# Will this change to a Trainium2 kernel pass its check?

The kernel runs 3 model parts in a row (starcoder3, gmlpb, pe) on the 8 cores of one Trainium2 chip. It is written with Tile and Bass and kept as a source tree under src/, which a build step joins into one file. The check builds it, runs it in the instruction-level simulator with the race detector on, and compares the outputs with a reference. The source before the change passes.

## The change

~~~diff
--- a/src/gmlpb/layer.py
+++ b/src/gmlpb/layer.py
@@ -1,7 +1,7 @@
 from src.common.exchange import meeting
 from src.common.order import section
 from src.common.root import Output
-from src.common.setup import turn_vectors, warm
+from src.common.setup import turn_vectors
 from src.gmlpb import features, loads, rows
 from src.gmlpb.config import ROWS, TILES
 from src.pe import layer as pe_layer
@@ -30,7 +30,6 @@
     late()
     features.values(k, b)
     k.rest.fill("gm_stats")
-    warm(k, 6, f"mix{b}")
     features.normalize(k, b)
     features.mix(k, b)
     features.output(k, b)
--- a/src/pe/layer.py
+++ b/src/pe/layer.py
@@ -8,10 +8,8 @@
 def early_loads(k):
     k.stream.send([loads.tables(k), loads.w_qkv(k), loads.weights(k, "o")])
 def late_loads(k):
+    k.stream.send([loads.weights(k, "up"), loads.weights(k, "down")])
     k.stream.send([loads.repeated(k, "pe_scales", ("ls_a", "ls_m")), loads.repeated(k, "pe_bias", ("b_o", "b_down"))])
-def last_loads(k):
-    k.stream.hold(["pe_recv2"])
-    k.stream.send([loads.weights(k, "up"), loads.weights(k, "down")])
 def send_parts(k, meet):
     for t in range(TILES):
         meet.scatter_rows(k.mem[f"pe_recv{t}"][:], k.mem[f"pe_part{t}"][:])
@@ -30,19 +28,18 @@
     for one in (*before, y1):
         one.write()
     k.rest.fill("pe_h")
+    late_loads(k)
     qkv.run(k)
     k.rest.fill("pe_qkv")
-    late_loads(k)
     recv = [m[f"pe_recv{t}"][:] for t in range(TILES)]
     high = [k.rest.output(range(2)), k.rest.output(range(2, 5))]
     with meeting(k, recv + [m["pe_h2"][:], high[0].all[:], *k.rest.buffers(range(3, 5))]) as meet:
         k.rest.send(meet, range(3, 5))
-        attend.run(k, k.rest.pieces(2))
+        attend.run(k, k.rest.pieces(3))
+        high[0].send(meet)
         send_parts(k, meet)
-        last_loads(k)
         owned.base(k, 0, lambda cols: m["gm_y"][0:48, :])
         k.rest.fill("pe_parts")
-        high[0].send(meet)
         with section(k, "pe_mid"):
             sums, turns = Ring([0, 1]), Ring([2, 3])
             ready = owned.collect_attention(k, sums)
--- a/src/schedule.py
+++ b/src/schedule.py
@@ -15,8 +15,8 @@
     k.stream, k.side_stream = Stream(k, "sp", k.sp, 12), Stream(k, "act", k.act, 5)
     with k.tc.manual_schedule():
         program(k)
-GAPS = {"upA": 2, "low": 3, "gm_norm": 1, "gm_h": 2, "gm_stats": 2, "gm_parts": 2}
-GAPS |= {"pe_h": 4, "pe_qkv": 2, "pe_parts": 3, "pe_h2": 5}
+GAPS = {"upA": 2, "low": 3, "gm_norm": 1, "gm_h": 3, "gm_stats": 2, "gm_parts": 2}
+GAPS |= {"pe_h": 4, "pe_qkv": 2, "pe_parts": 2, "pe_h2": 3}
 def program(k):
     k.rest = Rest(k, GAPS)
     setup.matrices(k)
--- a/src/starcoder3/layer.py
+++ b/src/starcoder3/layer.py
@@ -14,7 +14,7 @@
     k.stream.send([loads.rows(k)])
     k.side_stream.send([loads.affine(k), loads.vectors(k), loads.rotation(k), loads.bias_kv(k)])
     k.stream.send([load for g in range(4) for load in loads.w_kv(k, g)])
-    k.stream.send([loads.w_q(k, 0)])
+    k.stream.send([loads.w_q(k, g) for g in range(4)], max_dma_last_dim=768)
 def other_vectors(k):
     name, dmas = k.vec.loads(1, gm_loads.vectors(k) + pe_loads.vectors(k))
     dmas += k.vec.own_loads(1, gm_loads.own_vectors(k), GM_BLOCKS, GM_OWN)
@@ -26,8 +26,6 @@
         ln1.affine(k)
         ln1.run(k)
         ln1.send(k, meet)
-        k.stream.hold(["sc_h0"])
-        k.stream.send([loads.w_q(k, g) for g in range(1, 4)], max_dma_last_dim=768)
         kv.run(k)
         kv.send(k, meet)
         ln1.vectors(k)
~~~

## Review

The diff moves k.stream.send, drops two k.stream.hold calls, changes k.rest.pieces(2) to pieces(3) and edits GAPS. Where are the classes behind k.stream and k.rest defined, and where are hold, pieces, fill and output used across src?

~~~text
$ grep -rnE 'class (Stream|Rest|Output)|\.hold\(|def (hold|send|pieces|fill|output|buffers|meeting|section|warm)\b|rest\.(pieces|fill|output|buffers|send)|stream\.send|max_dma_last_dim' src
src/starcoder3/down.py:13:def send(k, meet, which, tiles):
src/starcoder3/layer.py:14:    k.stream.send([loads.rows(k)])
src/starcoder3/layer.py:15:    k.side_stream.send([loads.affine(k), loads.vectors(k), loads.rotation(k), loads.bias_kv(k)])
src/starcoder3/layer.py:16:    k.stream.send([load for g in range(4) for load in loads.w_kv(k, g)])
src/starcoder3/layer.py:17:    k.stream.send([loads.w_q(k, 0)])
src/starcoder3/layer.py:21:    k.stream.send([(name, dmas)] + gm_loads.biases(k))
src/starcoder3/layer.py:29:        k.stream.hold(["sc_h0"])
src/starcoder3/layer.py:30:        k.stream.send([loads.w_q(k, g) for g in range(1, 4)], max_dma_last_dim=768)
src/starcoder3/layer.py:35:    k.stream.hold(["sc_h3"])
src/starcoder3/layer.py:36:    k.stream.send(loads.residual(k))
src/starcoder3/layer.py:37:    k.stream.send([loads.w_o(k, h) for h in range(3)] + [loads.w_up(k, g) for g in range(4)])
src/starcoder3/layer.py:55:        k.stream.hold(["sc_recv2"])
src/starcoder3/layer.py:56:        k.stream.send([loads.w_down(k, b) for b in range(3)])
src/starcoder3/layer.py:78:    k.stream.hold(["sc_recv4"])
src/starcoder3/layer.py:79:    k.stream.send([loads.w_down(k, b) for b in range(3, UP_BLOCKS)])
src/starcoder3/layer.py:103:        k.rest.fill("upA")
src/starcoder3/layer.py:109:        k.rest.fill("low")
src/starcoder3/kv.py:28:def send(k, meet):
src/starcoder3/rest.py:7:class Rest:
src/starcoder3/rest.py:10:    def fill(self, gap):
src/starcoder3/rest.py:24:    def buffers(self, tiles):
src/starcoder3/rest.py:26:    def send(self, meet, tiles):
src/starcoder3/rest.py:41:    def pieces(self, n):
src/starcoder3/rest.py:45:    def output(self, tiles):
src/starcoder3/attend.py:34:    def pieces(self, i):
src/starcoder3/attend.py:46:def send(k, meet, tiles):
src/starcoder3/ln1.py:28:def send(k, meet):
src/starcoder3/residual.py:9:    k.pool.dma_start(out=x1[:], in_=row.to_broadcast([chunk.rows, WIDTH]), accum_op=OP.add, max_dma_last_dim=3072)
src/pe/layer.py:9:    k.stream.send([loads.tables(k), loads.w_qkv(k), loads.weights(k, "o")])
src/pe/layer.py:11:    k.stream.send([loads.repeated(k, "pe_scales", ("ls_a", "ls_m")), loads.repeated(k, "pe_bias", ("b_o", "b_down"))])
src/pe/layer.py:13:    k.stream.hold(["pe_recv2"])
src/pe/layer.py:14:    k.stream.send([loads.weights(k, "up"), loads.weights(k, "down")])
src/pe/layer.py:32:    k.rest.fill("pe_h")
src/pe/layer.py:34:    k.rest.fill("pe_qkv")
src/pe/layer.py:37:    high = [k.rest.output(range(2)), k.rest.output(range(2, 5))]
src/pe/layer.py:38:    with meeting(k, recv + [m["pe_h2"][:], high[0].all[:], *k.rest.buffers(range(3, 5))]) as meet:
src/pe/layer.py:39:        k.rest.send(meet, range(3, 5))
src/pe/layer.py:40:        attend.run(k, k.rest.pieces(2))
src/pe/layer.py:44:        k.rest.fill("pe_parts")
src/pe/layer.py:54:        k.rest.fill("pe_h2")
(60 lines in all)
~~~

The grep put Rest at src/starcoder3/rest.py:7 with fill at 10, send at 26, pieces at 41 and output at 45; it did not show the class Stream. How does Rest consume its work per gap, what happens if pieces(3) and the smaller GAPS leave a tile unfinished, and what does high[0].send require to be already issued?

~~~text
$ cat -n src/starcoder3/rest.py | sed -n '1,75p'
1	from src.common.order import Ring, section
2	from src.common.parts import Parts
3	from src.common.root import Output
4	from src.starcoder3 import down
5	from src.starcoder3.config import A, B, COLS, TILES
6	PIECES = COLS - 1
7	class Rest:
8	    def __init__(self, k, gaps):
9	        self.k, self.gaps, self.made, self.sent, self.summed, self.turn = k, gaps, 0, 0, 0, 0
10	    def fill(self, gap):
11	        n = self.gaps[gap]
12	        if not n:
13	            return
14	        k, groups = self.k, range(self.made, min(self.made + n, PIECES * TILES))
15	        if not groups:
16	            return self.sums(n)
17	        self.turn += 1
18	        with section(k, f"sc_rest{self.turn}"):
19	            parts = Parts(k, Ring([6, 7]), ("act",))
20	            for g in groups:
21	                down.group(k, parts, g // PIECES, 1 + g % PIECES)
22	            parts.banks.over(k)
23	        self.made = groups.stop
24	    def buffers(self, tiles):
25	        return [self.k.mem[f"sc_high_recv{t}"][:] for t in tiles]
26	    def send(self, meet, tiles):
27	        assert tiles.stop * PIECES <= self.made
28	        down.send(self.k, meet, "high", tiles)
29	        self.sent = tiles.stop
30	    def sums(self, n):
31	        k, last = self.k, PIECES if self.sent < TILES else 2 * PIECES
32	        steps = range(self.summed, min(self.summed + n, last))
33	        if not steps or self.sent < A.n:
34	            return
35	        with section(k, f"sc_sums{self.summed}"):
36	            banks = Ring([6, 7])
37	            for i in steps:
38	                down.high_rows(k, (A, B)[i // PIECES], 1 + i % PIECES, banks)
39	            banks.over(k)
40	        self.summed = steps.stop
41	    def pieces(self, n):
42	        steps = range(self.summed, self.summed + n)
43	        self.summed = steps.stop
44	        return [lambda banks, i=i: down.high_rows(self.k, (A, B)[i // PIECES], 1 + i % PIECES, banks) for i in steps]
45	    def output(self, tiles):
46	        k = self.k
47	        chunk = A if tiles.start < B.first else B
48	        def rows(t):
49	            first = 16 * (t - chunk.first)
50	            return k.mem[f"sc_x1{chunk.name}"][first : first + 16, :]
51	        out = k.outs[0][128 * tiles.start : 128 * tiles.stop, 512:]
52	        return Output(k, f"y0_high{tiles.start}", rows, 512 * COLS, out, tiles, 512)
~~~

The grep listed the uses of fill, pieces and output in src/pe/layer.py but not the whole order of that layer. What is the full order of early_loads, late_loads, the fills, attend.run, send_parts and high[0].send before the change, and what runs after line 44?

~~~text
$ cat -n src/pe/layer.py | sed -n '1,75p'
1	from src.common.exchange import meeting
2	from src.common.order import Ring, section
3	from src.common.parts import Parts
4	from src.common.root import LastOutput, Output
5	from src.gmlpb import rows
6	from src.pe import attend, enter, loads, mlp, owned, qkv
7	from src.pe.config import COLS, TILES
8	def early_loads(k):
9	    k.stream.send([loads.tables(k), loads.w_qkv(k), loads.weights(k, "o")])
10	def late_loads(k):
11	    k.stream.send([loads.repeated(k, "pe_scales", ("ls_a", "ls_m")), loads.repeated(k, "pe_bias", ("b_o", "b_down"))])
12	def last_loads(k):
13	    k.stream.hold(["pe_recv2"])
14	    k.stream.send([loads.weights(k, "up"), loads.weights(k, "down")])
15	def send_parts(k, meet):
16	    for t in range(TILES):
17	        meet.scatter_rows(k.mem[f"pe_recv{t}"][:], k.mem[f"pe_part{t}"][:])
18	def run(k, before):
19	    m = k.mem
20	    y1 = Output(k, "y1", lambda t: m["gm_y"][16 * t : 16 * t + 16, :], 512, k.outs[1][:, :], range(4))
21	    halves = [m[f"pe_out{j}"] for j in range(COLS)]
22	    y2 = LastOutput(k, halves, lambda t, cols: m[f"pe_y{cols.start // 512}"][16 * t : 16 * t + 16, :], k.outs[2], range(TILES))
23	    with meeting(k, [m["pe_h"][:], y1.all[:]]) as meet:
24	        rows.collect(k, 1, "gm_y")
25	        enter.stats(k)
26	        enter.norm(k)
27	        meet.gather_turned(m["pe_h"][:], m["pe_h_own"])
28	        y1.send(meet)
29	    enter.tables(k)
30	    for one in (*before, y1):
31	        one.write()
32	    k.rest.fill("pe_h")
33	    qkv.run(k)
34	    k.rest.fill("pe_qkv")
35	    late_loads(k)
36	    recv = [m[f"pe_recv{t}"][:] for t in range(TILES)]
37	    high = [k.rest.output(range(2)), k.rest.output(range(2, 5))]
38	    with meeting(k, recv + [m["pe_h2"][:], high[0].all[:], *k.rest.buffers(range(3, 5))]) as meet:
39	        k.rest.send(meet, range(3, 5))
40	        attend.run(k, k.rest.pieces(2))
41	        send_parts(k, meet)
42	        last_loads(k)
43	        owned.base(k, 0, lambda cols: m["gm_y"][0:48, :])
44	        k.rest.fill("pe_parts")
45	        high[0].send(meet)
46	        with section(k, "pe_mid"):
47	            sums, turns = Ring([0, 1]), Ring([2, 3])
48	            ready = owned.collect_attention(k, sums)
49	            owned.norm(k, ready, turns)
50	            sums.over(k)
51	            turns.over(k)
52	        meet.gather_turned(m["pe_h2"][:], m["pe_h2_own"])
53	        owned.base(k, 1, lambda cols: m["pe_x4"][:, cols])
54	        k.rest.fill("pe_h2")
55	    with meeting(k, recv + [high[1].all[:]] + [half[:] for half in halves]) as meet:
56	        high[1].send(meet)
57	        with section(k, "pe_mlp"):
58	            banks, parts = Ring([0, 1, 2, 3]), Parts(k, Ring([4, 5, 6, 7]))
59	            ready = mlp.up(k, banks)
60	            mlp.down(k, parts, ready[-1])
61	            banks.over(k)
62	            parts.banks.over(k)
63	        send_parts(k, meet)
64	        for one in high:
65	            one.write()
66	        for j in range(COLS):
67	            with section(k, f"pe_end{j}"):
68	                k.over(owned.collect_piece(k, 1, j, m[f"pe_y{j}"][:], Ring([j])), f"pe_y{j}")
69	            y2.send(meet, j)
70	    for j in range(COLS):
71	        y2.write(j)
~~~

The printed part of the grep did not show where the class of k.stream lies, although src/schedule.py in the diff builds it with Stream(k, "sp", k.sp, 12). Which lines define Stream and place the memory of pe_w and sc_w weights and of pe_recv2 and sc_h0?

~~~text
$ grep -rnE 'class Stream|import .*Stream|pe_recv|pe_part|pe_h2|sc_h0|pe_up|pe_down|pe_w|sc_wq|sc_w_q|w_q\b|pe_bias|pe_scales' src
src/starcoder3/layer.py:17:    k.stream.send([loads.w_q(k, 0)])
src/starcoder3/layer.py:29:        k.stream.hold(["sc_h0"])
src/starcoder3/layer.py:30:        k.stream.send([loads.w_q(k, g) for g in range(1, 4)], max_dma_last_dim=768)
src/starcoder3/q.py:10:        w = m[f"sc_wq{kt // 6}"][:, kt % 6, P * head : P * head + P]
src/starcoder3/plan.py:41:        at(f"sc_wq{g}", [128, 6, 384], BF16, RE + 4608 * g, ("start", "sc_q"))
src/starcoder3/loads.py:25:def w_q(k, g):
src/starcoder3/loads.py:26:    return whole(k, f"sc_wq{g}", tiles(k.ins["starcoder3_w_q"])[:, 6 * g : 6 * g + 6, :])
src/pe/owned.py:10:        bias = m["pe_bias"][:, which, :]
src/pe/owned.py:11:        k.DVE.mark(k.dve.tensor_tensor(bias, bias, m["pe_scales"][:, which, :], OP.mult))
src/pe/owned.py:15:            k.DVE.mark(k.dve.tensor_tensor(m["pe_x4"][:, cols], before(cols), m["pe_bias"][:, which, cols], OP.add))
src/pe/owned.py:18:    psum, summed = add_parts(k, bank, [m[f"pe_recv{t}"][:, cols] for t in range(TILES)], ROWS, [])
src/pe/owned.py:21:    banks.free(k.DVE.mark(k.dve.tensor_tensor(t, psum, m["pe_scales"][:, which, cols], OP.mult)))
src/pe/owned.py:33:        own, blocks = m["pe_h2_own"][:, 4 * g : 4 * g + 4, :], range(4 * g, 4 * g + 4)
src/pe/owned.py:37:    k.over(list(last.values()), "pe_h2_own")
src/pe/layer.py:11:    k.stream.send([loads.repeated(k, "pe_scales", ("ls_a", "ls_m")), loads.repeated(k, "pe_bias", ("b_o", "b_down"))])
src/pe/layer.py:13:    k.stream.hold(["pe_recv2"])
src/pe/layer.py:17:        meet.scatter_rows(k.mem[f"pe_recv{t}"][:], k.mem[f"pe_part{t}"][:])
src/pe/layer.py:36:    recv = [m[f"pe_recv{t}"][:] for t in range(TILES)]
src/pe/layer.py:38:    with meeting(k, recv + [m["pe_h2"][:], high[0].all[:], *k.rest.buffers(range(3, 5))]) as meet:
src/pe/layer.py:44:        k.rest.fill("pe_parts")
src/pe/layer.py:52:        meet.gather_turned(m["pe_h2"][:], m["pe_h2_own"])
src/pe/layer.py:54:        k.rest.fill("pe_h2")
src/pe/mlp.py:10:            moving, w = natural(m["pe_h2"][:, :, kt, :], 0, TILES), m["pe_wup"][:, kt, P * block : P * block + P]
src/pe/mlp.py:23:            pairs = [(m["pe_hid"][:, b, P * t : P * t + P], m["pe_wdown"][:, b, cols]) for b in range(UP_BLOCKS)]
src/pe/mlp.py:24:            parts.group(f"pe_part{t}", m[f"pe_part{t}"][:, cols], pairs, ready)
src/pe/plan.py:6:    at("pe_wqkv", [128, KT, 384], BF16, RC, ("gm_1", "pe_in"))
src/pe/plan.py:7:    at("pe_wo", [128, 1, WIDTH], BF16, RC + 2 * SLOT, ("gm_1", "pe_att"))
src/pe/plan.py:8:    at("pe_wup", [128, KT, 512], BF16, RE + 8192, ("pe_in", "pe_mlp"))
src/pe/plan.py:9:    at("pe_wdown", [128, UP_BLOCKS, WIDTH], BF16, RF, ("pe_in", "pe_mlp"))
src/pe/plan.py:10:    at("pe_scales", [ROWS, 2, WIDTH], BF16, RF + 8192, ("pe_att", "pe_mlp"))
src/pe/plan.py:11:    at("pe_bias", [ROWS, 2, WIDTH], BF16, RF + 12288, ("pe_att", "pe_mlp"))
src/pe/plan.py:18:    at("pe_h2_own", [128, KT, ROWS], BF16, places["h2own"] + 1792, ("pe_mid", "pe_mid"))
src/pe/plan.py:20:    at("pe_h2", [128, 8, KT, ROWS], BF16, RA + 6144, ("pe_mid", "pe_mlp"))
src/pe/plan.py:33:        at(f"pe_part{t}", [128, WIDTH], BF16, RA + 12800 + 2048 * t, ("pe_att", "pe_mlp"))
src/pe/plan.py:34:        at(f"pe_recv{t}", [128, WIDTH], BF16, RA + 18944 + 2048 * t, ("pe_att", "pe_mlp"))
src/pe/loads.py:12:    out = k.mem["pe_wqkv"]
src/pe/loads.py:13:    return "pe_wqkv", [(out[:, :, P * i : P * i + P], tiles(k.ins[f"pe_w_{name}"])) for i, name in enumerate("qkv")]
src/pe/loads.py:15:    return f"pe_w{name}", [(k.mem[f"pe_w{name}"][:], tiles(k.ins[f"pe_w_{name}"]))]
src/pe/attend.py:27:        pairs = [(m["pe_mix"][:, P * t : P * t + P], m["pe_wo"][:, 0, cols])]
src/pe/attend.py:28:        parts.group(f"pe_part{t}", m[f"pe_part{t}"][:, cols], pairs, mixed[t])
(51 lines in all)
~~~

The grep answered placement but not where Stream lies: pe_wup is at RE plus 8192, pe_wdown at RF, pe_scales and pe_bias at RF plus 8192 and 12288 with first stage pe_att, while the moved late_loads precedes qkv.run. Which tiles in src/pe/plan.py share those bytes and when do stages begin?

~~~text
$ cat -n src/pe/plan.py | sed -n '1,60p'
1	from src.common.kern import BF16, F32
2	from src.pe.config import COLS, KT, ROWS, TILES, TOKENS, UP_BLOCKS, WIDTH
3	from src.starcoder3.plan import RA, RC, RD, RE, RF, SLOT
4	def place(k, places):
5	    at, s = k.mem.place, places["att"]
6	    at("pe_wqkv", [128, KT, 384], BF16, RC, ("gm_1", "pe_in"))
7	    at("pe_wo", [128, 1, WIDTH], BF16, RC + 2 * SLOT, ("gm_1", "pe_att"))
8	    at("pe_wup", [128, KT, 512], BF16, RE + 8192, ("pe_in", "pe_mlp"))
9	    at("pe_wdown", [128, UP_BLOCKS, WIDTH], BF16, RF, ("pe_in", "pe_mlp"))
10	    at("pe_scales", [ROWS, 2, WIDTH], BF16, RF + 8192, ("pe_att", "pe_mlp"))
11	    at("pe_bias", [ROWS, 2, WIDTH], BF16, RF + 12288, ("pe_att", "pe_mlp"))
12	    at("pe_rot_raw", [128, 2, TILES, 32], BF16, RC + 2 * SLOT + 4096, ("gm_1", "pe_in"))
13	    at("pe_rot_wide", [128, 2, TILES, 128], BF16, RC + 2 * SLOT + 4480, ("gm_1", "pe_in"))
14	    at("pe_cos", [128, TOKENS], BF16, RC + 4 * SLOT, ("gm_1", "pe_in"))
15	    at("pe_sin", [128, TOKENS], BF16, RC + 4 * SLOT + 1024, ("gm_1", "pe_in"))
16	    at("pe_n", [ROWS, 512], BF16, places["h2own"], ("pe_in", "pe_in"))
17	    at("pe_h_own", [128, KT, ROWS], BF16, places["h2own"] + 1024, ("pe_in", "pe_in"))
18	    at("pe_h2_own", [128, KT, ROWS], BF16, places["h2own"] + 1792, ("pe_mid", "pe_mid"))
19	    at("pe_h", [128, 8, KT, ROWS], BF16, RA, ("pe_in", "pe_in"))
20	    at("pe_h2", [128, 8, KT, ROWS], BF16, RA + 6144, ("pe_mid", "pe_mlp"))
21	    at("pe_q", [128, TOKENS], BF16, s, ("pe_in", "pe_att"))
22	    at("pe_k", [128, TOKENS], BF16, s + 768, ("pe_in", "pe_att"))
23	    at("pe_v", [128, TILES, 128], BF16, s + 1536, ("pe_in", "pe_att"))
24	    for i in range(3):
25	        at(f"pe_raw{i}", [128, TOKENS], BF16, s + 7680 + 768 * i, ("pe_in", "pe_in"))
26	        at(f"pe_p{i}", [128, TOKENS], BF16, s + 7680 + 768 * i, ("pe_att", "pe_att"))
27	        at(f"pe_pT{i}", [128, TOKENS], BF16, s + 9984 + 768 * i, ("pe_att", "pe_att"))
28	    for i in range(4):
29	        turn = s + 9984 + 768 * i if i < 3 else places["mix"] + 768
30	        at(f"pe_turn{i}", [128, TOKENS], BF16, turn, ("pe_in", "pe_in"))
31	    at("pe_mix", [128, TOKENS], BF16, places["mix"], ("pe_att", "pe_att"))
32	    for t in range(TILES):
33	        at(f"pe_part{t}", [128, WIDTH], BF16, RA + 12800 + 2048 * t, ("pe_att", "pe_mlp"))
34	        at(f"pe_recv{t}", [128, WIDTH], BF16, RA + 18944 + 2048 * t, ("pe_att", "pe_mlp"))
35	    at("pe_x4", [ROWS, WIDTH], F32, RA + 25088, ("pe_mid", "pe_mlp"))
36	    at("pe_t", [ROWS, WIDTH], F32, RD + 25600, ("pe_mid", "pe_mlp"))
37	    at("pe_n2", [ROWS, WIDTH], BF16, RD + 29696, ("pe_mid", "pe_mid"))
38	    at("pe_hid", [128, UP_BLOCKS, TOKENS], BF16, places["mix"] + 768, ("pe_mlp", "pe_mlp"))
39	    for j in range(COLS):
40	        at(f"pe_y{j}", [ROWS, 512], BF16, RD + 31744 + 1024 * j, ("pe_mlp", "end"))
41	        at(f"pe_out{j}", [128, TILES, 512], BF16, RA + 3072 * j, ("pe_mlp", "end"))
42	    assert COLS == 2
~~~

src/pe/plan.py showed no earlier owner of those bytes; lines 8 to 11 use RE and RF from src/starcoder3/plan.py, which the earlier grep also gave for sc_wq at line 41. Which tiles there and at which stages cover RE plus 8192, RF plus 8192 and RE plus 4608 times g?

~~~text
$ cat -n src/starcoder3/plan.py | sed -n '1,76p'
1	from src.common.kern import BF16, F32
2	from src.starcoder3.config import A, B, CHUNKS, COLS, GROUPS, HALF, HEADS, KT, ROWS, TILES, TOKENS, UP_BLOCKS, WIDTH
3	SLOT = 6144
4	RA, RB, RC, RD, RE, RF, S = 0, 31232, 61952, 92672, 129536, 147968, 166400
5	def place(k, s):
6	    at = k.mem.place
7	    weights(at)
8	    first_norm(at)
9	    for i, c in enumerate(CHUNKS):
10	        at(f"sc_x1{c.name}", [c.rows, WIDTH], BF16, s + 6144 * i, ("start", "end"))
11	    s += 12288
12	    at("sc_bias_kv", [1, 512], BF16, s, ("start", "sc_kv"))
13	    places = {"bias0": s, "att": s + 4096, "mix": s + 16640, "h2own": s + 20480, "end": s + 24320}
14	    attention(at, places)
15	    for h in range(2):
16	        at(f"sc_h2A_own{h}", [128, HALF, A.rows], BF16, places["bias0"] + 2048 + 768 * h, ("sc_collectA", "sc_upA"))
17	        own = places["end"] + 3200 if h else places["h2own"] + 2560
18	        at(f"sc_h2B_own{h}", [128, HALF, B.rows], BF16, own, ("sc_collectA", "sc_upA"))
19	        at(f"sc_h2A{h}", [128, 8, HALF, A.rows], BF16, RA + 6400 * h, ("sc_collectA", "sc_upA"))
20	        at(f"sc_h2B{h}", [128, 8, HALF, B.rows], BF16, RA + 12800 + 9216 * h, ("sc_collectA", "sc_upB"))
21	    at("sc_hidA", [128, UP_BLOCKS, 256], BF16, places["att"], ("sc_upA", "gm_1"))
22	    at("sc_hidB", [128, UP_BLOCKS, 384], BF16, places["att"] + 3072, ("sc_upA", "pe_in"))
23	    at("sc_n2A", [A.rows, WIDTH], BF16, RB, ("sc_collectA", "sc_collectA"))
24	    at("sc_n2B", [48, WIDTH], BF16, RB + SLOT, ("sc_collectA", "sc_upA"))
25	    for t in range(TILES):
26	        at(f"sc_part{t}", [128, WIDTH], BF16, RB + SLOT * t, ("sc_att", "sc_att" if t < 2 else "sc_collectA"))
27	        at(f"sc_recv{t}", [128, WIDTH], BF16, RC + SLOT * t, ("sc_att", "sc_collectA"))
28	        at(f"sc_low_part{t}", [128, 512], BF16, RB + SLOT * t, ("sc_upB", "gm_0"))
29	        at(f"sc_low_recv{t}", [128, 512], BF16, RC + SLOT * t, ("sc_upA", "gm_0"))
30	        at(f"sc_high_part{t}", [128, 512 * (COLS - 1)], BF16, RB + SLOT * t + 1024, ("gm_0", "pe_in"))
31	        at(f"sc_high_recv{t}", [128, 512 * (COLS - 1)], BF16, RD + 5120 * t, ("gm_0", "end"))
32	    at("sc_affine", [128, 4, KT], F32, places["end"] + 2560, ("start", "sc_upA"))
33	    at("vec_rows1", [128, 128], BF16, places["end"] + 2944, ("start", "sc_upA"))
34	    at("sc_affine_raw", [128, 4, KT], BF16, RC + 4 * SLOT + 1280, ("start", "sc_ln1"))
35	    at("sc_y0", [ROWS, 512], BF16, places["end"], ("gm_0", "end"))
36	    return places
37	def weights(at):
38	    for g in range(4):
39	        at(f"sc_wk{g}", [128, 6, 256], BF16, RB + SLOT * g, ("start", "sc_kv"))
40	        at(f"sc_wv{g}", [128, 6, 256], BF16, RB + SLOT * g + 3072, ("start", "sc_kv"))
41	        at(f"sc_wq{g}", [128, 6, 384], BF16, RE + 4608 * g, ("start", "sc_q"))
42	        at(f"sc_wup{g}", [128, 6, 768], BF16, RD + 9216 * g, ("start", "sc_upB"))
43	    for h in range(HEADS):
44	        at(f"sc_wo{h}", [128, WIDTH], BF16, RF + SLOT * h, ("start", "sc_collectA"))
45	    for b in range(UP_BLOCKS):
46	        base, first = (RE, "sc_att") if b < 3 else (RF, "sc_upA")
47	        at(f"sc_wdown{b}", [128, WIDTH], BF16, base + SLOT * (b % 3), (first, "gm_1"))
48	def first_norm(at):
49	    at("sc_x", [ROWS, WIDTH], BF16, RC, ("start", "sc_ln1"))
50	    at("sc_n", [ROWS, WIDTH], BF16, RC + SLOT, ("start", "sc_ln1"))
51	    own, all_ = RC + 2 * SLOT, RA
52	    for g, n in enumerate(GROUPS):
53	        at(f"sc_h_own{g}", [128, n, ROWS], BF16, own, ("start", "sc_kv"))
54	        at(f"sc_h{g}", [128, 8, n, ROWS], BF16, all_ + 256 * (g == 3), ("start", "sc_q"))
55	        own, all_ = own + 160 * n, all_ + 1280 * n
56	    at("sc_k_rows", [ROWS, 256], BF16, RC + 2 * SLOT + 3840, ("start", "sc_kv"))
57	    at("sc_k_dup", [128, 8, ROWS], BF16, RC + 2 * SLOT + 4352, ("start", "sc_kv"))
58	    at("sc_v_dup", [ROWS, 8, 128], BF16, RC + 3 * SLOT, ("start", "sc_kv"))
59	    at("sc_rot_raw", [128, 2, TILES, 64], BF16, RC + 3 * SLOT + 2048, ("start", "sc_ln1"))
60	    at("vec_rows0", [128, 128], BF16, RC + 3 * SLOT + 4608, ("start", "sc_q"))
61	    at("sc_k_raw", [128, 8, ROWS], BF16, RC + 4 * SLOT, ("start", "sc_q"))
62	def attention(at, places):
63	    s = places["att"]
64	    at("sc_q", [128, HEADS, TOKENS], BF16, s, ("sc_q", "sc_att"))
65	    at("sc_kT", [128, TOKENS], BF16, s + 3840, ("sc_q", "sc_att"))
66	    at("sc_v", [128, TILES, 128], BF16, s + 5120, ("sc_kv", "sc_att"))
67	    for i in range(3):
68	        at(f"sc_p{i}", [128, 512], BF16, s + 6400 + 1024 * i, ("sc_att", "sc_att"))
69	        at(f"sc_pT{i}", [128, 512], BF16, s + 9472 + 1024 * i, ("sc_att", "sc_att"))
70	        at(f"sc_raw{i}", [128, 384], BF16, s + 6400 + 768 * i, ("sc_q", "sc_q"))
71	    for i in range(4):
72	        at(f"sc_turn{i}", [128, 384], BF16, s + 8704 + 768 * i, ("sc_q", "sc_q"))
73	    at("sc_mix", [128, HEADS, TOKENS], BF16, places["mix"], ("sc_att", "sc_collectA"))
74	    at("sc_cos", [128, TOKENS], BF16, places["h2own"], ("start", "sc_q"))
75	    at("sc_sin", [128, TOKENS], BF16, places["h2own"] + 1280, ("start", "sc_q"))
~~~

src/starcoder3/plan.py showed sc_wdown at RE and RF until gm_1, overlapping pe_wup, pe_wdown, pe_scales and pe_bias; sc_wq at RE starts at stage start. Open hazards are those overwrites, the lost holds on the sp queue, the GAPS sums, and warm. Where do Stream and warm, other RE or RF tenants, high_rows and the rest callers lie?

~~~text
$ grep -rnE 'class Stream|def (warm|hold|send|high_rows|meeting|place|over)\b|\bR[EF]\b.*\(|[ (]hold\(|rest\.send|rest\.fill|class Output|Chunk\(|^(GM_|TILES|BLOCKS|COLS|A|B)\b.*=' src
src/starcoder3/down.py:13:def send(k, meet, which, tiles):
src/starcoder3/down.py:23:def high_rows(k, chunk, j, banks):
src/starcoder3/config.py:6:TILES, WINDOW_TILES = 5, 4
src/starcoder3/config.py:10:COLS = WIDTH // 512
src/starcoder3/config.py:19:A, B = Chunk("A", 0, 2), Chunk("B", 2, 3)
src/starcoder3/layer.py:103:        k.rest.fill("upA")
src/starcoder3/layer.py:109:        k.rest.fill("low")
src/starcoder3/kv.py:28:def send(k, meet):
src/starcoder3/plan.py:5:def place(k, s):
src/starcoder3/plan.py:41:        at(f"sc_wq{g}", [128, 6, 384], BF16, RE + 4608 * g, ("start", "sc_q"))
src/starcoder3/plan.py:44:        at(f"sc_wo{h}", [128, WIDTH], BF16, RF + SLOT * h, ("start", "sc_collectA"))
src/starcoder3/plan.py:46:        base, first = (RE, "sc_att") if b < 3 else (RF, "sc_upA")
src/starcoder3/rest.py:26:    def send(self, meet, tiles):
src/starcoder3/attend.py:46:def send(k, meet, tiles):
src/starcoder3/ln1.py:28:def send(k, meet):
src/pe/config.py:8:COLS = WIDTH // 512
src/pe/layer.py:32:    k.rest.fill("pe_h")
src/pe/layer.py:34:    k.rest.fill("pe_qkv")
src/pe/layer.py:39:        k.rest.send(meet, range(3, 5))
src/pe/layer.py:44:        k.rest.fill("pe_parts")
src/pe/layer.py:54:        k.rest.fill("pe_h2")
src/pe/plan.py:4:def place(k, places):
src/pe/plan.py:8:    at("pe_wup", [128, KT, 512], BF16, RE + 8192, ("pe_in", "pe_mlp"))
src/pe/plan.py:9:    at("pe_wdown", [128, UP_BLOCKS, WIDTH], BF16, RF, ("pe_in", "pe_mlp"))
src/pe/plan.py:10:    at("pe_scales", [ROWS, 2, WIDTH], BF16, RF + 8192, ("pe_att", "pe_mlp"))
src/pe/plan.py:11:    at("pe_bias", [ROWS, 2, WIDTH], BF16, RF + 12288, ("pe_att", "pe_mlp"))
src/common/kern.py:25:    def over(self, points, *names):
src/common/arena.py:17:    def place(self, name, shape, dtype, offset, life):
src/common/stream.py:1:class Stream:
src/common/stream.py:6:    def hold(self, names):
src/common/stream.py:13:    def send(self, loads, **how):
src/common/order.py:28:    def over(self, k):
src/common/setup.py:6:def place(k, offset):
src/common/setup.py:40:def warm(k, n, name, bank=7):
src/common/root.py:2:class Output:
src/common/root.py:6:    def send(self, meet):
src/common/root.py:15:    def send(self, meet, i):
src/common/attention.py:52:    def over(self):
src/common/exchange.py:36:def meeting(k, outs, stream=None, n=None):
src/gmlpb/config.py:6:BLOCKS = ((0, 128), (128, 64))
(47 lines in all)
~~~

The grep put Stream at src/common/stream.py:1 with hold at 6 and send at 13, warm at src/common/setup.py:40, and showed no RE or RF tenant beyond the two plans. What do hold and send wait on, how are overwritten bytes guarded, and how does the slot count of 12 bound the loads in flight?

~~~text
$ cat -n src/common/stream.py | sed -n '1,40p'
1	class Stream:
2	    def __init__(self, k, name, engine, depth):
3	        self.k, self.name, self.engine, self.turn = k, name, engine, 0
4	        self.held = k.tc.alloc_semaphore(f"{name}_held")
5	        self.ring = [k.tc.alloc_semaphore(f"{name}{i}") for i in range(depth)]
6	    def hold(self, names):
7	        done = {}
8	        with self.k.tc.tile_critical(name=f"{self.name}_hold{self.turn}", done=done):
9	            tensors = [self.k.mem[x][:] for x in names]
10	            self.engine.keepalive_nop([self.engine.lower_ap(x) for x in tensors])
11	            self.engine.nop().then_inc(self.held, 1)
12	            done[(self.held, 1)] = tensors
13	    def send(self, loads, **how):
14	        assert len(loads) <= len(self.ring)
15	        done = {}
16	        with self.k.tc.tile_critical(name=f"{self.name}_{self.turn}", done=done):
17	            for name, dmas, *sources in loads:
18	                sem = self.ring[self.turn % len(self.ring)]
19	                self.turn += 1
20	                for out, in_ in dmas:
21	                    self.engine.dma_start(out=out, in_=in_, **how).then_inc(sem, 16)
22	                done[(sem, 16 * len(dmas))] = [self.k.mem[x][:] for x in (name, *sources)]
~~~

src/common/stream.py showed that send reuses ring semaphores and targets 16 per dma, while hold makes sp touch named tensors. How many sp loads precede w_q?

~~~text
$ cat -n src/starcoder3/layer.py | sed -n '1,80p'
1	from src.common.exchange import meeting
2	from src.common.order import Ring, section
3	from src.common.parts import Parts
4	from src.common.setup import warm
5	from src.gmlpb import layer as gm_layer
6	from src.gmlpb import loads as gm_loads
7	from src.gmlpb import positions as gm_positions
8	from src.gmlpb.config import BLOCKS as GM_BLOCKS
9	from src.gmlpb.config import OWN as GM_OWN
10	from src.pe import loads as pe_loads
11	from src.starcoder3 import attend, down, kv, ln1, loads, q, residual, up
12	from src.starcoder3.config import A, B, COLS, TILES, UP_BLOCKS
13	def first_loads(k):
14	    k.stream.send([loads.rows(k)])
15	    k.side_stream.send([loads.affine(k), loads.vectors(k), loads.rotation(k), loads.bias_kv(k)])
16	    k.stream.send([load for g in range(4) for load in loads.w_kv(k, g)])
17	    k.stream.send([loads.w_q(k, 0)])
18	def other_vectors(k):
19	    name, dmas = k.vec.loads(1, gm_loads.vectors(k) + pe_loads.vectors(k))
20	    dmas += k.vec.own_loads(1, gm_loads.own_vectors(k), GM_BLOCKS, GM_OWN)
21	    k.stream.send([(name, dmas)] + gm_loads.biases(k))
22	def queries(k):
23	    m = k.mem
24	    with meeting(k, [m[f"sc_h{g}"][:] for g in range(4)] + [m["sc_k_raw"][:], m["sc_v"][:]]) as meet:
25	        warm(k, 34, "start")
26	        ln1.affine(k)
27	        ln1.run(k)
28	        ln1.send(k, meet)
29	        k.stream.hold(["sc_h0"])
30	        k.stream.send([loads.w_q(k, g) for g in range(1, 4)], max_dma_last_dim=768)
31	        kv.run(k)
32	        kv.send(k, meet)
33	        ln1.vectors(k)
34	        ln1.tables(k)
35	    k.stream.hold(["sc_h3"])
36	    k.stream.send(loads.residual(k))
37	    k.stream.send([loads.w_o(k, h) for h in range(3)] + [loads.w_up(k, g) for g in range(4)])
38	    other_vectors(k)
39	    for c in (A, B):
40	        residual.add_bias(k, c, "b_o")
41	    q.run(k)
42	def attention(k):
43	    m, woven = k.mem, attend.Woven(k)
44	    outs = [m[f"sc_recv{t}"][:] for t in range(TILES)] + [m[f"sc_h2{c.name}{half}"][:] for c in (A, B) for half in range(2)]
45	    with meeting(k, outs) as meet:
46	        woven.run("sc_att0", 11)
47	        attend.send(k, meet, [0, 1])
48	        def sum_piece(mixed, j):
49	            residual.collect_piece(k, A, j, woven.banks)
50	        woven.run("sc_att1", 2)
51	        woven.extra = [lambda mixed, j=j: sum_piece(mixed, j) for j in range(COLS)]
52	        woven.parts.evacuate_by(("act",))
53	        woven.run("sc_att2", 1)
54	        attend.send(k, meet, [2])
55	        k.stream.hold(["sc_recv2"])
56	        k.stream.send([loads.w_down(k, b) for b in range(3)])
57	        woven.run("sc_att3", 2)
58	        residual.norm(k, A)
59	        woven.run("sc_att4", 1)
60	        parts = Parts(k, Ring([6, 7]), ("act",))
61	        def last_pieces(half):
62	            attend.project(k, parts, TILES - 1, half)
63	            parts.banks.over(k)
64	        residual.turn_and_send(k, A, meet, [1, 2, 3], last_pieces)
65	        with section(k, "sc_att5"):
66	            for j in range(2, COLS):
67	                attend.project(k, parts, TILES - 1, j)
68	            parts.banks.over(k)
69	        attend.send(k, meet, range(3, TILES))
70	        residual.add_bias(k, A, "b_down")
71	        gm_layer.vectors(k)
72	        up.blocks(k, A, 0)
73	        sum_b(k)
74	        up.blocks(k, A, 1, range(2))
75	        residual.turn_and_send(k, B, meet, [0, 1, 6, 7])
76	        up.blocks(k, A, 1, range(2, UP_BLOCKS))
77	        residual.add_bias(k, B, "b_down")
78	    k.stream.hold(["sc_recv4"])
79	    k.stream.send([loads.w_down(k, b) for b in range(3, UP_BLOCKS)])
80	    gm_layer.weights(k)
~~~

src/starcoder3/layer.py showed one rows load, the w_kv loads, then w_q 0 ahead of hold sc_h0, and w_q 1 to 3 after it; the lines after 80 were not printed. With the hold gone, src/common/stream.py line 18 may reuse a semaphore early. What do the docs say of tile_critical, done semaphores and their reuse?

~~~text
$ grep -rnE 'tile_critical|done\[|done=|done dict|same semaphore|reus.*semaphore|semaphore.*reus' docs
(library or docs, not printed)
~~~

The docs grep pointed to programming-models/02-tile.md lines 118 to 160, where values in done count from section entry and sections may share a semaphore. Whether an earlier increment still in flight on a shared semaphore is waited for at entry remains open for w_q 3. What do those lines say of entry waits and earlier increments?

~~~text
$ cat -n docs/trainium-docs/programming-models/02-tile.md | sed -n '116,175p'
(library or docs, not printed)
~~~

Tile's page showed that, for a semaphore listed in done=, an increment by the section's own core is held back until the count of the section before it is full (increments from other cores are excepted), which closes ring reuse across sections. Still open are how often gm_h fills run, where tiles 0 to 2 are sent, whether attend emits three pieces, and what the exchange waits on. Which src lines show these?

~~~text
$ grep -rnE 'rest\.(send|fill)\(|\bpieces\b|\bextra\b|gm_layer\.run|wait_inc|sems\b|high_recv|for b in range\(len\(|BLOCKS\)\)' src
src/starcoder3/down.py:26:    received = [m[f"sc_high_recv{t}"][:, 512 * (j - 1) : 512 * j] for t in chunk.tiles]
src/starcoder3/layer.py:51:        woven.extra = [lambda mixed, j=j: sum_piece(mixed, j) for j in range(COLS)]
src/starcoder3/layer.py:76:        up.blocks(k, A, 1, range(2, UP_BLOCKS))
src/starcoder3/layer.py:103:        k.rest.fill("upA")
src/starcoder3/layer.py:109:        k.rest.fill("low")
src/starcoder3/plan.py:31:        at(f"sc_high_recv{t}", [128, 512 * (COLS - 1)], BF16, RD + 5120 * t, ("gm_0", "end"))
src/starcoder3/rest.py:25:        return [self.k.mem[f"sc_high_recv{t}"][:] for t in tiles]
src/starcoder3/rest.py:41:    def pieces(self, n):
src/starcoder3/up.py:18:def blocks(k, chunk, half, which=range(UP_BLOCKS)):
src/starcoder3/attend.py:27:        self.k, self.extra = k, []
src/starcoder3/attend.py:33:        self.it = weave(k, self.att, steps, HEADS, self.mixed_out, self.pieces)
src/starcoder3/attend.py:34:    def pieces(self, i):
src/starcoder3/attend.py:40:        return work + [self.extra.pop(0) for _ in range(min(2, len(self.extra)))]
src/starcoder3/ln1.py:14:        scaled = center_scale(k, n[:], m["sc_x"][:], m["small"][:, 48:50], None, pieces=2)
src/starcoder3/residual.py:26:    return center_scale(k, n[:], x1[:], mv, None, pieces=3)
src/starcoder3/residual.py:35:def turn_and_send(k, chunk, meet, free, pieces=lambda half: None):
src/starcoder3/residual.py:40:            pieces(half)
src/pe/owned.py:30:    scaled = center_scale(k, m["pe_n2"][:], m["pe_x4"][:], mv, rstd, pieces=2)
src/pe/layer.py:32:    k.rest.fill("pe_h")
src/pe/layer.py:34:    k.rest.fill("pe_qkv")
src/pe/layer.py:39:        k.rest.send(meet, range(3, 5))
src/pe/layer.py:40:        attend.run(k, k.rest.pieces(2))
src/pe/layer.py:44:        k.rest.fill("pe_parts")
src/pe/layer.py:54:        k.rest.fill("pe_h2")
src/pe/attend.py:20:def run(k, extra):
src/pe/attend.py:29:    def pieces(i):
src/pe/attend.py:31:        others = [lambda mixed, work=extra.pop(0): work(banks)] if extra else []
src/pe/attend.py:37:        mixed = yield from weave(k, att, steps, HEADS, mixed_out, pieces)
src/pe/attend.py:39:            for piece in pieces(i):
src/schedule.py:27:    low = gm_layer.run(k)
src/common/norm_rows.py:17:def center_scale(k, out, x, mv, ready, pieces=1):
src/common/norm_rows.py:20:    n = width // pieces
src/common/norm_rows.py:22:    for i in range(pieces):
src/common/weave.py:2:def weave(k, att, steps, heads, mixed_out, pieces, act_turns=lambda i: i % 3 == 2):
src/common/weave.py:5:        work = list(pieces(i))
src/common/root.py:7:        pieces = [(lambda r, i=i: self.all[i, r], self.rows(t)) for i, t in enumerate(self.tiles)]
src/common/root.py:8:        meet.to_root(self.all[:], pieces)
src/common/root.py:18:        pieces = [(lambda r, t=t: buffer[16 * r : 16 * r + 16, t, :], self.rows(t, cols)) for t in self.tiles]
src/common/root.py:19:        meet.to_root(buffer[:], pieces)
src/common/collect.py:5:def add_parts(k, bank, received, rows, extra):
(54 lines in all)
~~~

The grep showed that src/pe/attend.py takes at most one extra per pieces call (line 31), that a loop at line 39 calls pieces as well, and that high_rows reads sc_high_recv (down.py line 26); it did not print the gmlpb fills, the sends of tiles 0 to 2, or the exchange's waits. What does the check return for the changed kernel?

## Verdict

1. The change loads sc_wq1 to sc_wq3 without hold sc_h0, loads the pe weights after fill pe_h, rebalances GAPS and drops warm.
2. Ring reuse: stream.py line 18 cycles 12 semaphores. Tile's page says that an increment of a semaphore listed in done=, made by the section's own core, is held back until the count of the section before it is full, so reuse across sections should not mix counts. Closed.
3. sc_wq lies at RE from stage start (starcoder3/plan.py line 41); no earlier tenant was seen.
4. pe_wup and pe_wdown overwrite sc_wdown at RE and RF. The weight loads are traced right after fill pe_h, so the aim is that every down.group call is traced by the end of pe_h. PIECES * TILES is 5 * 5 = 25. If each gm gap fills for both blocks, upA 2, low 3, twice (1 + 3 + 2 + 2) and pe_h 4 give 25, exactly enough. The old assert at rest.py line 27 agrees: 5 + 14 + 4 + 2 = 25. The gmlpb calls were not printed; likely closed. This risk weighs most.
5. Sums: pe_qkv 2 and pieces 3 finish the five A steps before high[0].send; pe_parts 2 and pe_h2 3 finish the five B steps. This needs tiles 0 to 2 sent earlier, likely as rest.send starts at 3. attend.py lines 31 and 39 likely take three pieces; the number of calls is unread, open.
6. Exchange waits are unread, open; the old B sums also ran inside that meeting, so a cycle is unlikely. Removing warm likely changes only timing.

Forecast: passes.

## The check

~~~text
tile_stack_starcoder3_gmlpb_pe.py: 50 modules, 1772 lines
Relative error of output 0 in the simulator: 5.283e-03
Relative error of output 1 in the simulator: 7.853e-03
Relative error of output 2 in the simulator: 8.303e-03
1 passed
~~~

## What the pass rests on

The check passed with relative errors of 5.283e-03, 7.853e-03 and 8.303e-03, which does not show why. The safety likely rests on late_loads following fill pe_h, because pe_wup and pe_wdown overlie sc_wdown. Which sc_wdown blocks does down.group read from src/starcoder3/down.py for each group, and in what columns?

~~~text
$ cat -n src/starcoder3/down.py | sed -n '1,40p'
1	from src.common.collect import add_parts, shifted
2	from src.common.kern import OP
3	from src.starcoder3.config import A, B, CHUNKS, COLS, P, ROWS, UP_BLOCKS
4	def group(k, parts, t, j, ready=None):
5	    m, chunk = k.mem, A if t < B.first else B
6	    hid, at = m[f"sc_hid{chunk.name}"], P * (t - chunk.first)
7	    pairs = [(hid[:, b, at : at + P], m[f"sc_wdown{b}"][:, 512 * j : 512 * j + 512]) for b in range(UP_BLOCKS)]
8	    if j == 0:
9	        parts.group(f"sc_low_part{t}", m[f"sc_low_part{t}"][:], pairs, ready)
10	    else:
11	        out = m[f"sc_high_part{t}"][:, 512 * (j - 1) : 512 * j]
12	        parts.group(f"sc_high_part{t}", out, pairs, ready)
13	def send(k, meet, which, tiles):
14	    for t in tiles:
15	        meet.scatter_rows(k.mem[f"sc_{which}_recv{t}"][:], k.mem[f"sc_{which}_part{t}"][:])
16	def low_rows(k, bank):
17	    m, cols = k.mem, slice(0, 512)
18	    received = [m[f"sc_low_recv{t}"][:] for t in range(5)]
19	    residual = [(shifted(k, c.rows, 16 * c.first, ROWS), m[f"sc_x1{c.name}"][:, cols]) for c in CHUNKS]
20	    psum, summed = add_parts(k, bank, received, ROWS, residual)
21	    k.DVE.wait(summed)
22	    return k.DVE.mark(k.dve.tensor_copy(m["sc_y0"][:], psum))
23	def high_rows(k, chunk, j, banks):
24	    m, rows, cols, bank = k.mem, chunk.rows, slice(512 * j, 512 * j + 512), banks.take(k.PE)
25	    x1 = m[f"sc_x1{chunk.name}"]
26	    received = [m[f"sc_high_recv{t}"][:, 512 * (j - 1) : 512 * j] for t in chunk.tiles]
27	    psum, summed = add_parts(k, bank, received, rows, [])
28	    k.DVE.wait(summed)
29	    point = k.DVE.mark(k.dve.tensor_tensor(x1[:, cols], psum, x1[:, cols], OP.add))
30	    banks.free(point)
31	    return point
32	assert COLS == 6
~~~

The grep left open how often the gm gaps are filled and where tiles 0 to 2 are sent, since those gmlpb lines lay beyond the printed ones. Which lines in src/gmlpb call rest.fill and rest.send, and under which loop over blocks do they stand?

~~~text
$ grep -rnE 'rest\.(send|fill|buffers)|for b|def ' src/gmlpb/layer.py
9:def vectors(k):
12:def weights(k):
13:    for b in range(2):
16:def buffers(k, b):
19:def block(k, b, x, meet, late):
22:    k.rest.fill("gm_norm")
26:    k.rest.fill("gm_h")
32:    k.rest.fill("gm_stats")
38:    k.rest.fill("gm_parts")
39:def run(k):
42:    outs = buffers(k, 0) + buffers(k, 1) + k.rest.buffers(range(3)) + [low.all[:]]
47:        block(k, 1, lambda: m["gm_x"][:], meet, lambda: k.rest.send(meet, range(3)))
~~~

down.py line 7 reads every b of sc_wdown in range(UP_BLOCKS), and gmlpb/layer.py fills four gaps in block, with rest.send of range(3) at line 47; those lines show block 1 but not the call for block 0. Does the kernel still pass when late_loads is traced ahead of fill pe_h?

The traced order of fill pe_h before late_loads guards sc_wdown1 and sc_wdown2, which share bytes with pe_wup at RE plus 8192, and sc_wdown3 and sc_wdown4, which share bytes with pe_wdown at RF. With late_loads traced first, the four down groups of pe_h should wait for those loads and then read the pe weights through the sc_wdown names, so the simulator should report a read of bytes last written through another tensor.

~~~diff
--- a/src/pe/layer.py
+++ b/src/pe/layer.py
@@ -27,8 +27,8 @@
     enter.tables(k)
     for one in (*before, y1):
         one.write()
+    late_loads(k)
     k.rest.fill("pe_h")
-    late_loads(k)
     qkv.run(k)
     k.rest.fill("pe_qkv")
     recv = [m[f"pe_recv{t}"][:] for t in range(TILES)]
~~~

Bad read: the build likely accepts the kernel, and the simulator likely stops at a matmul of down.group in fill pe_h that reads sc_wdown bytes last written as pe_wup or pe_wdown.

~~~text
tile_stack_starcoder3_gmlpb_pe.py: 50 modules, 1772 lines
E   concourse.bass_interp.WorkerFailure: Worker process crashed during simulation: 2 (exit code 1), 3 (exit code 1), 4 (exit code 1), 5 (exit code 1), 6 (exit code 1), 7 (exit code 1), 8 (exit code 1)
E   Worker 2 raised RuntimeError: Attempt to read data for sbuf tensor timed_kernel/sc_wdown1_128 (id: 39) accessed memory that's potentially conflicting with
E     - timed_kernel/pe_wup_274 (debug: Some(OpDebugInfo(OpDebugInfoData { op_name: None, tensorizer_id: None, filename: Some("tile_stack_starcoder3_gmlpb_pe.py"), lineno: Some(31), bass_funcname: Some("common_arena__Arena.place"), kernel_name: Some("test_tile_stack_starcoder3_gmlpb_pe:timed_kernel"), 
E    [len(self.mem_ids) = 228]
E   caused by RuntimeError: in instruction I-7850: OpDebugInfo(OpDebugInfoData { op_name: None, tensorizer_id: None, filename: Some("tile_stack_starcoder3_gmlpb_pe.py"), lineno: Some(192), bass_funcname: Some("common_parts__Parts.group"), kernel_name: Some("test_tile_stack_starcoder3_gmlpb_pe:timed_kernel"), 
E   (The other workers' errors are in this exception's `raised`, and on stderr.)
1 failed
~~~

## Why

In src/pe/layer.py the changed kernel traces late_loads, which loads pe_wup and pe_wdown, after fill pe_h. sc_wdown1 occupies RE + 6144 to RE + 12288, and pe_wup begins at RE + 8192, so the two share bytes. Each down.group reads every sc_wdown block (src/starcoder3/down.py line 7). That version passed; with only late_loads and fill pe_h swapped, worker 2 stopped in Parts.group, where a read of sc_wdown1 met bytes potentially conflicting with pe_wup. The runs do not isolate the new GAPS counts, the removed holds, the reuse of ring semaphores, the earlier high[0].send or the dropped warm call. In these runs, tracing the pe_wup and pe_wdown loads after the down.group calls of fill pe_h held, while tracing them ahead of those calls failed at a read of sc_wdown1.

Read before the verdict: src/starcoder3/rest.py:1-75, src/pe/layer.py:1-75, src/pe/plan.py:1-60, src/starcoder3/plan.py:1-76, src/common/stream.py:1-40, src/starcoder3/layer.py:1-80, docs/trainium-docs/programming-models/02-tile.md:116-175.
